# Will this change to a Trainium2 kernel pass its check?

The kernel runs 3 model parts in a row (fnetl, yuan, dsdec) on the 8 cores of one Trainium2 chip. It is written with Tile and Bass and kept as a source tree under src/, which a build step joins into one file. The check builds it, runs it in the instruction-level simulator with the race detector on, and compares the outputs with a reference. The source before the change passes.

## The change

~~~diff
--- a/src/dsdec/stage_attend.py
+++ b/src/dsdec/stage_attend.py
@@ -2,7 +2,7 @@
 from src.common.constants import BLOCKS
 from src.common.layout import cols
 from src.dsdec import new_token
-from src.dsdec.config import KC, MINE, SCALE, TILES
+from src.dsdec.config import KC, MINE, TILES
 ACTF, ALU, AX, BF = mybir.ActivationFunctionType, mybir.AluOpType, mybir.AxisListType, mybir.dt.bfloat16
 ROWS = 96
 def scores(kit):
@@ -29,19 +29,17 @@
     nc, a, pe, act, dve = kit.nc, kit.arena, kit.pe, kit.act, kit.dve
     stat = a["STAT"]
     top, total = stat[:ROWS, 16:19], stat[:ROWS, 24:27]
-    best, low, whole, rate = (stat[:ROWS, 32 + j : 33 + j] for j in range(4))
+    low, whole, rate = (stat[:ROWS, 32 + j : 33 + j] for j in range(3))
     banks = [a.bank(0, 512, rows=ROWS), a.bank(1, 512, rows=ROWS), a.bank(2, 1, rows=ROWS)]
     for i, bank in enumerate(banks):
         pe.hold(nc.vector, counts[i])
         dve.tick(nc.vector.tensor_reduce(top[:, i : i + 1], bank, AX.X, ALU.max))
     dve.chain()
-    dve.tick(nc.vector.tensor_reduce(best, top, AX.X, ALU.max))
-    dve.chain()
-    dve.hold(nc.scalar, dve.tick(nc.vector.tensor_scalar_mul(low, best, -SCALE)))
+    dve.hold(nc.scalar, dve.tick(nc.vector.tensor_reduce(low, top, AX.X, ALU.max, negate=True)))
     done = []
     for i, bank in enumerate(banks):
         cols = slice(512 * i, 512 * i + 512) if i < 2 else slice(1024, 1025)
-        ins = nc.scalar.activation(a["PR"][:ROWS, cols], bank, ACTF.Exp, bias=low, scale=SCALE, accum_out=total[:, i : i + 1])
+        ins = nc.scalar.activation(a["PR"][:ROWS, cols], bank, ACTF.Exp, bias=low, accum_out=total[:, i : i + 1])
         done.append(act.tick(ins))
     act.hold(nc.vector, done[2])
     dve.tick(nc.vector.tensor_reduce(whole, total, AX.X, ALU.add))
--- a/src/dsdec/stage_queries.py
+++ b/src/dsdec/stage_queries.py
@@ -1,6 +1,6 @@
 from concourse import mybir
 from src.dsdec import small_norm
-from src.dsdec.config import B, DOWN, KC, KD, LAST
+from src.dsdec.config import B, DOWN, KC, KD, LAST, SCALE
 ACTF = mybir.ActivationFunctionType
 def contract(kit, out, weights, first, count, moving):
     for k in range(KD):
@@ -29,16 +29,16 @@
             for k in range(KC):
                 ins = nc.tensor.matmul(latent[:, k, :], a["WUKT"][:, head, 128 * k : 128 * k + 128], a["QB"][:, head, :], start=True, stop=True)
             line, engine = (dve, nc.vector) if head else (act, nc.scalar)
-            copy = nc.vector.tensor_copy if head else nc.scalar.copy
+            scaled = nc.vector.tensor_scalar_mul if head else nc.scalar.mul
             pe.hold(engine, pe.tick(ins))
             out = a["QS"][:, :, 0:24].rearrange("p s (k b h) -> p k s b h", k=KC, h=2)[:, :, :, :, head]
-            line.tick(copy(out, by_owner(latent)))
+            line.tick(scaled(out, by_owner(latent), SCALE))
         turned = a.bank(4, 2 * B, rows=64).rearrange("p (h t) -> p h t", h=2)
         for head in range(2):
             ins = nc.tensor.matmul(turned[:, head, :], a["M3"][:64, 0:64], a["QB"][:64, 2 + head, :], start=True, stop=True)
         pe.hold(nc.scalar, pe.tick(ins))
         out = a["QS"][:64, :, 24:30].rearrange("p s (b h) -> p h s b", h=2)
-        act.tick(nc.scalar.copy(out, by_owner(turned)))
+        act.tick(nc.scalar.mul(out, by_owner(turned), SCALE))
         s.ends(pe, *a.get("SQ3", "ONES_B", "H3T", "WQ3", "WKV", "WUKT", "QB", "M3"))
         s.ends(act, *a.get("GX", "SQ3", "LNR", "EPS", "QB", "QS"))
         s.ends(dve, *a.get("GX", "HT3", "H3T", "LNR", "VECB", "QS"))
--- a/src/yuan/attend.py
+++ b/src/yuan/attend.py
@@ -1,72 +1,118 @@
 from concourse import mybir
 from src.common.constants import CAUSAL
-from src.yuan.config import SCALE, T, TT
-from src.yuan.project import place_of
+from src.yuan.config import T, TT
+from src.yuan.project import Projection, keys, queries
 ACTF, ALU, AX = mybir.ActivationFunctionType, mybir.AluOpType, mybir.AxisListType
-SCORES = ((7, 0, 1), (4, 5, 6))
-TURNED, MIXED = (2, 3), (7, 4)
-def softmax(kit, head, scored):
+SCORES = ((4, 5, 6), (7, 0, 1))
+TURNED, MIXED = (5, 6), (2, 3)
+STARTS = (0, 320, 520)
+class Head:
+    def __init__(self, kit, head):
+        self.kit, self.head = kit, head
+        stat = kit.arena["STAT"][:, 16 + 16 * head : 32 + 16 * head]
+        self.low, self.total, self.rate = (stat[:, 3 * j : 3 * j + 3] for j in range(3))
+        self.scored, self.found, self.raised, self.scaled = [], [], [], []
+    def weights(self, i):
+        first, rows = TT[i]
+        return self.kit.arena["P"][:rows, self.head, i, : first + rows]
+    def score(self):
+        kit, nc, a = self.kit, self.kit.nc, self.kit.arena
+        k, q, ident = keys(kit, self.head), queries(kit, self.head), a["CB"]
+        for i, (first, rows) in enumerate(TT):
+            s = a.bank(SCORES[self.head][i], first + rows, rows=rows)
+            nc.tensor.matmul(s, q[:, first : first + rows], k[:, : first + rows], start=True, stop=False)
+            causal = ident[:rows, CAUSAL : CAUSAL + rows]
+            ins = nc.tensor.matmul(s[:, first : first + rows], ident[:rows, :rows], causal, start=False, stop=True)
+            self.scored.append(kit.pe.tick(ins))
+    def maxima(self):
+        kit, nc = self.kit, self.kit.nc
+        for i, (first, rows) in enumerate(TT):
+            kit.pe.hold(nc.vector, self.scored[i])
+            s = kit.arena.bank(SCORES[self.head][i], first + rows, rows=rows)
+            self.found.append(kit.dve.tick(nc.vector.tensor_reduce(self.low[:rows, i : i + 1], s, AX.X, ALU.max, negate=True)))
+    def exponentials(self):
+        kit, nc = self.kit, self.kit.nc
+        for i, (first, rows) in enumerate(TT):
+            kit.dve.hold(nc.scalar, self.found[i])
+            s = kit.arena.bank(SCORES[self.head][i], first + rows, rows=rows)
+            ins = nc.scalar.activation(
+                self.weights(i), s, ACTF.Exp, bias=self.low[:rows, i : i + 1], accum_out=self.total[:rows, i : i + 1]
+            )
+            self.raised.append(kit.act.tick(ins))
+    def normalise(self):
+        kit, nc = self.kit, self.kit.nc
+        for i, (_, rows) in enumerate(TT):
+            kit.act.hold(nc.vector, self.raised[i])
+            kit.dve.tick(nc.vector.reciprocal(self.rate[:rows, i : i + 1], self.total[:rows, i : i + 1]))
+        for i, (_, rows) in enumerate(TT):
+            kit.dve.hold(nc.vector, kit.dve.n - 2 + i if i == 0 else kit.dve.n)
+            w = self.weights(i)
+            self.scaled.append(kit.dve.tick(nc.vector.tensor_scalar_mul(w, w, self.rate[:rows, i : i + 1])))
+    def turn(self):
+        kit, nc, a = self.kit, self.kit.nc, self.kit.arena
+        flat = a.bank(TURNED[self.head], 600, dtype=mybir.dt.bfloat16)
+        for i, (first, rows) in enumerate(TT):
+            kit.dve.hold(nc.tensor, self.scaled[i])
+            for j in range(i + 1):
+                at, cols = STARTS[j] + first - TT[j][0], TT[j][1]
+                block = a["P"][:rows, self.head, i, TT[j][0] : TT[j][0] + cols]
+                ins = nc.tensor.transpose(flat[:cols, at : at + rows], block, a["CB"][:rows, :rows])
+        return kit.pe.tick(ins)
+    def turned_leave(self, full, line, engine):
+        kit, a = self.kit, self.kit.arena
+        copy = kit.nc.scalar.copy if line is kit.act else kit.nc.vector.tensor_copy
+        flat = a.bank(TURNED[self.head], 600, dtype=mybir.dt.bfloat16)
+        kit.pe.hold(engine, full)
+        for j, (first, rows) in enumerate(TT):
+            ins = copy(a["PTT"][:rows, self.head, j, : T - first], flat[:rows, STARTS[j] : STARTS[j] + T - first])
+        return line.tick(ins)
+    def mix(self):
+        a, out = self.kit.arena, self.kit.arena.bank(MIXED[self.head], T)
+        for j, (first, rows) in enumerate(TT):
+            v = a["V"][:rows, j, 128 * self.head : 128 * self.head + 128]
+            ins = self.kit.nc.tensor.matmul(out[:, first:], v, a["PTT"][:rows, self.head, j, : T - first], start=j == 0, stop=j == 2)
+        return self.kit.pe.tick(ins)
+def run(kit, s):
     nc, a, pe, act, dve = kit.nc, kit.arena, kit.pe, kit.act, kit.dve
-    stat = a["STAT"][:, 16 + 16 * head : 32 + 16 * head]
-    top, low, total, rate = (stat[:, 3 * j : 3 * j + 3] for j in range(4))
-    counts = []
-    for i, (first, rows) in enumerate(TT):
-        pe.hold(nc.vector, scored[i])
-        s = a.bank(SCORES[head][i], first + rows, rows=rows)
-        dve.tick(nc.vector.tensor_reduce(top[:rows, i : i + 1], s, AX.X, ALU.max))
-        dve.chain()
-        n = dve.tick(nc.vector.tensor_scalar_mul(low[:rows, i : i + 1], top[:rows, i : i + 1], -SCALE))
-        dve.hold(nc.scalar, n)
-        p = a["P"][:rows, head, i, : first + rows]
-        ins = nc.scalar.activation(p, s, ACTF.Exp, bias=low[:rows, i : i + 1], scale=SCALE, accum_out=total[:rows, i : i + 1])
-        counts.append(act.tick(ins))
-    out = []
-    for i, (first, rows) in enumerate(TT):
-        act.hold(nc.vector, counts[i])
-        dve.tick(nc.vector.reciprocal(rate[:rows, i : i + 1], total[:rows, i : i + 1]))
-        dve.chain()
-        p = a["P"][:rows, head, i, : first + rows]
-        out.append(dve.tick(nc.vector.tensor_scalar_mul(p, p, rate[:rows, i : i + 1])))
-    return out
-def run(kit, turned, v_done):
-    nc, a, pe, act, dve = kit.nc, kit.arena, kit.pe, kit.act, kit.dve
-    ident, probs, mixed = a["CB"], [], []
-    for line, count in v_done:
+    p, heads = Projection(kit), [Head(kit, 0), Head(kit, 1)]
+    p.raw(0)
+    p.raw(1)
+    p.turn(0)
+    p.raw(2)
+    p.turn(1)
+    p.raw(3)
+    s.ends(pe, *a.get("GZ", "WK", "WQ"))
+    p.turn(2)
+    act.hold(nc.tensor, p.turned[1])
+    heads[0].score()
+    heads[0].maxima()
+    heads[0].exponentials()
+    p.turn(3)
+    act.hold(nc.tensor, p.turned[3])
+    dve.hold(nc.tensor, p.products[3])
+    heads[1].score()
+    heads[1].maxima()
+    kit.pool.hold(nc.tensor, p.by_block)
+    full = [p.values(0), p.values(1)]
+    act.hold(nc.tensor, heads[0].raised[0])
+    full.append(p.values(2))
+    s.ends(pe, *a.get("GZC", "WV"))
+    heads[0].normalise()
+    heads[1].exponentials()
+    p.values_leave(0, full[0], act, nc.scalar)
+    p.values_leave(1, full[1], dve, nc.vector)
+    p.values_leave(2, full[2], dve, nc.vector)
+    act.hold(nc.tensor, heads[0].raised[1])
+    turned = heads[0].turned_leave(heads[0].turn(), act, nc.scalar)
+    heads[1].normalise()
+    act.hold(nc.tensor, turned)
+    for line, count in p.values_out:
         line.hold(nc.tensor, count)
-    act.hold(nc.tensor, turned[-1])
-    for head in range(2):
-        k, q = a["QK"][:, place_of("WK", head), :], a["QK"][:, place_of("WQ", head), :]
-        scored = []
-        for i, (first, rows) in enumerate(TT):
-            s = a.bank(SCORES[head][i], first + rows, rows=rows)
-            nc.tensor.matmul(s, q[:, first : first + rows], k[:, : first + rows], start=True, stop=False)
-            ins = nc.tensor.matmul(
-                s[:, first : first + rows], ident[:rows, :rows], ident[:rows, CAUSAL : CAUSAL + rows], start=False, stop=True
-            )
-            scored.append(pe.tick(ins))
-        probs.append(softmax(kit, head, scored))
-    for head in range(2):
-        flat = a.bank(TURNED[head], 600, dtype=mybir.dt.bfloat16)
-        starts = (0, 320, 520)
-        for i, (first, rows) in enumerate(TT):
-            dve.hold(nc.tensor, probs[head][i])
-            for j in range(i + 1):
-                at, cols = starts[j] + first - TT[j][0], TT[j][1]
-                p = a["P"][:rows, head, i, TT[j][0] : TT[j][0] + cols]
-                ins = nc.tensor.transpose(flat[:cols, at : at + rows], p, ident[:rows, :rows])
-        line, engine = (act, nc.scalar) if head else (dve, nc.vector)
-        copy = nc.scalar.copy if head else nc.vector.tensor_copy
-        pe.hold(engine, pe.tick(ins))
-        for j, (first, rows) in enumerate(TT):
-            ins = copy(a["PTT"][:rows, head, j, : T - first], flat[:rows, starts[j] : starts[j] + T - first])
-        line.hold(nc.tensor, line.tick(ins))
-        out = a.bank(MIXED[head], T)
-        for j, (first, rows) in enumerate(TT):
-            ins = nc.tensor.matmul(
-                out[:, first:], a["V"][:rows, j, 128 * head : 128 * head + 128], a["PTT"][:rows, head, j, : T - first],
-                start=j == 0, stop=j == 2,
-            )
-        pe.hold(nc.scalar, pe.tick(ins))
-        mixed.append(act.tick(nc.scalar.copy(a["MIX"][:, head, :], out)))
-    return mixed
+    mixed = heads[0].mix()
+    turned = heads[1].turned_leave(heads[1].turn(), dve, nc.vector)
+    pe.hold(nc.scalar, mixed)
+    act.tick(nc.scalar.copy(a["MIX"][:, 0, :], a.bank(MIXED[0], T)))
+    dve.hold(nc.tensor, turned)
+    pe.hold(nc.scalar, heads[1].mix())
+    return act.tick(nc.scalar.copy(a["MIX"][:, 1, :], a.bank(MIXED[1], T)))
 
--- a/src/yuan/project.py
+++ b/src/yuan/project.py
@@ -1,60 +1,58 @@
 from concourse import mybir
 from src.common.constants import TURN_Y
-from src.yuan.config import KZ, T, TT
+from src.yuan.config import KZ, SCALE, T, TT
 MULT = mybir.AluOpType.mult
 ORDER = (("WK", 0), ("WQ", 0), ("WK", 1), ("WQ", 1))
-RAW, TURNED, V_BANKS = (0, 1), (2, 3), (4, 5, 6)
-def place_of(name, head):
-    return ORDER.index((name, head))
-def run(kit):
-    nc, a, pe, act, dve, pool = kit.nc, kit.arena, kit.pe, kit.act, kit.dve, kit.pool
-    z = a["GZ"][:].rearrange("p r (k t) -> p r k t", k=KZ)
-    products, turned, v_done = [], [], []
-    def raw(j):
-        name, head = ORDER[j]
+RAW, TURNED, VALUES = (0, 1), (2, 3), (2, 3, 4)
+class Projection:
+    def __init__(self, kit):
+        self.kit, a = kit, kit.arena
+        self.z = a["GZ"][:].rearrange("p r (k t) -> p r k t", k=KZ)
+        self.products, self.turns, self.turned, self.values_out = [], [], [], []
+        by_block = a["GZC"][:].rearrange("p k (r t) -> p k r t", r=8)
+        self.by_block = kit.pool.tick(kit.nc.gpsimd.tensor_copy(by_block, self.z.rearrange("p r k t -> p k r t")))
+    def raw(self, j):
+        kit, (name, head) = self.kit, ORDER[j]
+        nc, a, pe, dve = kit.nc, kit.arena, kit.pe, kit.dve
         if j >= 2:
-            dve.hold(nc.tensor, products[j - 2])
+            dve.hold(nc.tensor, self.products[j - 2])
         out = a.bank(RAW[j % 2], T)
         for k in range(KZ):
-            ins = nc.tensor.matmul(out, a[name][:, k, 128 * head : 128 * head + 128], z[:, :, k, :], start=k == 0, stop=k == KZ - 1)
+            w = a[name][:, k, 128 * head : 128 * head + 128]
+            ins = nc.tensor.matmul(out, w, self.z[:, :, k, :], start=k == 0, stop=k == KZ - 1)
         pe.hold(nc.vector, pe.tick(ins))
         if j >= 2:
-            pe.hold(nc.vector, turn_counts[j - 2])
+            pe.hold(nc.vector, self.turns[j - 2])
         ab = a["AB"][:, j % 2]
         nc.vector.tensor_tensor(ab[:, 0, :], out, a["COS2"][:], MULT)
-        products.append(dve.tick(nc.vector.tensor_tensor(ab[:, 1, :], out, a["SIN2"][:], MULT)))
-    turn_counts = []
-    def turn(j):
+        self.products.append(dve.tick(nc.vector.tensor_tensor(ab[:, 1, :], out, a["SIN2"][:], MULT)))
+    def turn(self, j):
+        kit = self.kit
+        nc, a, pe, act, dve = kit.nc, kit.arena, kit.pe, kit.act, kit.dve
         if j >= 2:
-            act.hold(nc.tensor, turned[j - 2])
-        dve.hold(nc.tensor, products[j])
+            act.hold(nc.tensor, self.turned[j - 2])
+        dve.hold(nc.tensor, self.products[j])
         out, ab = a.bank(TURNED[j % 2], T), a["AB"][:, j % 2]
         nc.tensor.matmul(out, a["CB"][:, :128], ab[:, 0, :], start=True, stop=False)
         ins = nc.tensor.matmul(out, a["CB"][:, TURN_Y : TURN_Y + 128], ab[:, 1, :], start=False, stop=True)
-        turn_counts.append(pe.tick(ins))
-        pe.hold(nc.scalar, turn_counts[j])
-        turned.append(act.tick(nc.scalar.copy(a["QK"][:, j, :], out)))
-    by_block = pool.tick(nc.gpsimd.tensor_copy(a["GZC"][:].rearrange("p k (r t) -> p k r t", r=8), z.rearrange("p r k t -> p k r t")))
-    def values(i):
-        first, count = TT[i]
-        out = a.bank(V_BANKS[i], 256, rows=count)
+        self.turns.append(pe.tick(ins))
+        pe.hold(nc.scalar, self.turns[j])
+        scale = SCALE if ORDER[j][0] == "WQ" else 1.0
+        self.turned.append(act.tick(nc.scalar.mul(a["QK"][:, j, :], out, scale)))
+    def values(self, i):
+        kit, (first, count) = self.kit, TT[i]
+        out = kit.arena.bank(VALUES[i], 256, rows=count)
         for k in range(KZ):
-            ins = nc.tensor.matmul(out, a["GZC"][:, k, first : first + count], a["WV"][:, k, :], start=k == 0, stop=k == KZ - 1)
-        line, engine = (act, nc.scalar) if i == 1 else (dve, nc.vector)
-        pe.hold(engine, pe.tick(ins))
-        copy = nc.scalar.copy if line is act else nc.vector.tensor_copy
-        v_done.append((line, line.tick(copy(a["V"][:count, i, :], out))))
-    raw(0)
-    raw(1)
-    turn(0)
-    raw(2)
-    turn(1)
-    raw(3)
-    turn(2)
-    pool.hold(nc.tensor, by_block)
-    values(0)
-    turn(3)
-    values(1)
-    values(2)
-    return turned, v_done
+            z = kit.arena["GZC"][:, k, first : first + count]
+            ins = kit.nc.tensor.matmul(out, z, kit.arena["WV"][:, k, :], start=k == 0, stop=k == KZ - 1)
+        return kit.pe.tick(ins)
+    def values_leave(self, i, full, line, engine):
+        kit, count = self.kit, TT[i][1]
+        copy = kit.nc.scalar.copy if line is kit.act else kit.nc.vector.tensor_copy
+        kit.pe.hold(engine, full)
+        self.values_out.append((line, line.tick(copy(kit.arena["V"][:count, i, :], kit.arena.bank(VALUES[i], 256, rows=count)))))
+def keys(kit, head):
+    return kit.arena["QK"][:, ORDER.index(("WK", head)), :]
+def queries(kit, head):
+    return kit.arena["QK"][:, ORDER.index(("WQ", head)), :]
 
--- a/src/yuan/stage_attention.py
+++ b/src/yuan/stage_attention.py
@@ -1,22 +1,20 @@
 from src.common import evacuate
 from src.common.layout import cols
-from src.yuan import attend, project
+from src.yuan import attend
 from src.yuan.config import KD, ROWS
 def run(kit):
     nc, a, pe, act, dve = kit.nc, kit.arena, kit.pe, kit.act, kit.dve
     with kit.section("yuan_attention") as s:
         kit.warm(5, 7)
-        turned, v_done = project.run(kit)
+        mixed = attend.run(kit, s)
         kit.stream.feed(40, after=(pe, 2))
-        s.ends(pe, *a.get("GZ", "GZC", "WK", "WQ", "WV"))
         s.ends(kit.pool, *a.get("GZ", "GZC"))
-        mixed = attend.run(kit, turned, v_done)
-        act.hold(nc.tensor, mixed[-1])
+        act.hold(nc.tensor, mixed)
         def product(m, out):
             for h in range(2):
                 ins = nc.tensor.matmul(out, a["WO"][:, h, cols(m)], a["MIX"][:, h, :], start=h == 0, stop=h == 1)
             return ins
-        evacuate.by_receiver(kit, s, KD, (0, 1, 2, 3, 5, 6), product, per_part=8, tokens=ROWS)
+        evacuate.by_receiver(kit, s, KD, (4, 7, 0, 1, 5, 6), product, per_part=8, tokens=ROWS)
         s.ends(pe, *a.get("AB", "QK", "V", "P", "PTT", "MIX", "WO", "CB", "ONES_B"))
         s.ends(act, *a.get("QK", "V", "P", "PTT", "MIX", "STAT"))
         s.ends(dve, *a.get("AB", "COS2", "SIN2", "V", "P", "PTT", "STAT"))
~~~

## Review

The first question is which files make up src/, and where the kit, the arena, the lines with hold, tick and chain, and the yuan and dsdec configurations lie.

~~~text
$ wc -l src/*
    1 src/NAME
  206 src/build.py
   33 src/common/arena.py
   54 src/common/constants.py
   19 src/common/evacuate.py
   40 src/common/exchange.py
   13 src/common/fold.py
   23 src/common/kit.py
   12 src/common/layout.py
   13 src/common/lines.py
   45 src/common/norm.py
  132 src/common/plan.py
   27 src/common/section.py
   50 src/common/stream.py
   24 src/dsdec/config.py
   29 src/dsdec/loads.py
   27 src/dsdec/new_token.py
   14 src/dsdec/small_norm.py
  108 src/dsdec/stage_attend.py
   50 src/dsdec/stage_cache.py
   47 src/dsdec/stage_ffn.py
   24 src/dsdec/stage_finish.py
   26 src/dsdec/stage_out.py
   45 src/dsdec/stage_queries.py
   13 src/fnetl/config.py
   66 src/fnetl/dft.py
   16 src/fnetl/loads.py
   96 src/fnetl/stage_ffn.py
   41 src/fnetl/stage_norm.py
   29 src/fnetl/stage_rows.py
    5 src/main.py
   78 src/schedule.py
   71 src/yuan/attend.py
   19 src/yuan/config.py
   20 src/yuan/enter.py
   24 src/yuan/loads.py
   35 src/yuan/prepare.py
   59 src/yuan/project.py
   23 src/yuan/stage_attention.py
   57 src/yuan/stage_ffn.py
   29 src/yuan/stage_finish.py
   39 src/yuan/stage_norm.py
 1782 total
~~~

The list shows src/common with kit.py, lines.py, arena.py, section.py, stream.py, evacuate.py and plan.py, and src/yuan and src/dsdec with the changed files. The next question is what lines.py says that hold, tick and chain do, since every new wait in the change relies on them.

~~~text
$ cat -n src/common/lines.py | sed -n '1,13p'
1	class Line:
2	    def __init__(self, tc, engine, name):
3	        self.engine = engine
4	        self.sem = tc.alloc_semaphore(f"line_{name}")
5	        self.n = 0
6	    def tick(self, instruction):
7	        instruction.then_inc(self.sem, 1)
8	        self.n += 1
9	        return self.n
10	    def hold(self, engine, count=None):
11	        engine.wait_ge(self.sem, self.n if count is None else count)
12	    def chain(self):
13	        self.engine.wait_ge(self.sem, self.n)
~~~

lines.py shows that tick adds one and hold waits for at least a count. The list shows section.py with 27 lines. The question is what ends() records and what it does at the point of the call, since the change moves the ends of GZ, WK, WQ, GZC and WV into attend.run.

~~~text
$ cat -n src/common/section.py | sed -n '1,27p'
1	class Section:
2	    def __init__(self, kit, name):
3	        self.kit, self.done = kit, {}
4	        self.guard = kit.tc.tile_critical(name=name, done=self.done)
5	    def __enter__(self):
6	        for line in self.kit.lines:
7	            line.n = 0
8	        self.kit.arena.touched.clear()
9	        self.kit.arena.used.clear()
10	        self.kit.stream.enter(self)
11	        self.guard.__enter__()
12	        return self
13	    def ends(self, line, *tensors):
14	        self.at(line.sem, line.n, tensors)
15	    def ends_all(self, *lines):
16	        for line in lines:
17	            self.ends(line, *(self.kit.arena.banks[i] for i in sorted(self.kit.arena.touched)))
18	    def at(self, sem, value, tensors):
19	        self.done.setdefault((sem, value), []).extend(t[:] for t in tensors)
20	    def __exit__(self, *exc):
21	        listed = {t.name for tensors in self.done.values() for t in tensors}
22	        missing = {name for name in self.kit.arena.used if self.kit.arena.placed[name].name not in listed}
23	        assert exc[0] or not missing, f"done= leaves out {sorted(missing)}: the section would drain"
24	        for line in self.kit.lines:
25	            if line.n:
26	                self.at(line.sem, line.n, ())
27	        return self.guard.__exit__(*exc)
~~~

section.py lines 13 to 19 show that ends() records a semaphore and its count at the call, and lines 5 to 7 that each section restarts the counts. Among the hazards named by the change is the new bank order (4, 7, 0, 1, 5, 6) in evacuate.by_receiver. The question is which waits evacuate.py puts ahead of each bank's reuse.

~~~text
$ cat -n src/common/evacuate.py | sed -n '1,19p'
1	from src.common import fold
2	def by_receiver(kit, s, blocks, banks, product, *, per_part, tokens):
3	    nc, a, pe = kit.nc, kit.arena, kit.pe
4	    left = []
5	    for m in range(blocks):
6	        bank = banks[m % len(banks)]
7	        if m >= len(banks):
8	            line, count = left[m - len(banks)]
9	            line.hold(nc.tensor, count)
10	        out = a.bank(bank, 8 * tokens)
11	        ins = product(m, out)
12	        line, engine = (kit.dve, nc.vector) if m % 2 else (kit.act, nc.scalar)
13	        copy = nc.vector.tensor_copy if m % 2 else nc.scalar.copy
14	        pe.hold(engine, pe.tick(ins))
15	        part = fold.part_view(kit, m // per_part, per_part)
16	        left.append((line, line.tick(copy(part[:, :, m % per_part, :], out.rearrange("p (s t) -> p s t", s=8)))))
17	        if m % per_part == per_part - 1:
18	            s.ends(kit.act, a[f"OUT{m // per_part}"])
19	            s.ends(kit.dve, a[f"OUT{m // per_part}"])
~~~

Among the hazards to settle are bank reuse in PSUM, AB and QK waits, the DVE self-ordering in normalise, the early ends of GZ, WK, WQ, GZC and WV, and the scale fold in dsdec. The question is what the dsdec score stage does with the new token, starting with stage_attend.py.

~~~text
$ cat -n src/dsdec/stage_attend.py | sed -n '1,75p'
1	from concourse import mybir
2	from src.common.constants import BLOCKS
3	from src.common.layout import cols
4	from src.dsdec import new_token
5	from src.dsdec.config import KC, MINE, SCALE, TILES
6	ACTF, ALU, AX, BF = mybir.ActivationFunctionType, mybir.AluOpType, mybir.AxisListType, mybir.dt.bfloat16
7	ROWS = 96
8	def scores(kit):
9	    nc, a, pe = kit.nc, kit.arena, kit.pe
10	    counts = []
11	    for half in range(2):
12	        cols = slice(512 * half, 512 * half + 512)
13	        for k in range(KC + 1):
14	            for b in range(MINE):
15	                q, keys = (a["QP"][:, k, b, :], a["LATT"][:, k, b, cols]) if k < KC else (a["QP"][:64, k, b, :], a["ROTT"][:64, b, cols])
16	                out = a.bank(half, 512)[32 * b : 32 * b + 32, :]
17	                ins = nc.tensor.matmul(out, q, keys, start=k == 0, stop=k == KC)
18	        counts.append(pe.tick(ins))
19	    return counts
20	def new_score(kit):
21	    nc, a, pe = kit.nc, kit.arena, kit.pe
22	    for b in range(MINE):
23	        for k in range(KC + 1):
24	            rows = 128 if k < KC else 64
25	            out = a.bank(2, 1)[32 * b : 32 * b + 32, :]
26	            ins = nc.tensor.matmul(out, a["QP"][:rows, k, b, :], a["LNT"][:rows, k, b : b + 1], start=k == 0, stop=k == KC)
27	    return pe.tick(ins)
28	def softmax(kit, counts):
29	    nc, a, pe, act, dve = kit.nc, kit.arena, kit.pe, kit.act, kit.dve
30	    stat = a["STAT"]
31	    top, total = stat[:ROWS, 16:19], stat[:ROWS, 24:27]
32	    best, low, whole, rate = (stat[:ROWS, 32 + j : 33 + j] for j in range(4))
33	    banks = [a.bank(0, 512, rows=ROWS), a.bank(1, 512, rows=ROWS), a.bank(2, 1, rows=ROWS)]
34	    for i, bank in enumerate(banks):
35	        pe.hold(nc.vector, counts[i])
36	        dve.tick(nc.vector.tensor_reduce(top[:, i : i + 1], bank, AX.X, ALU.max))
37	    dve.chain()
38	    dve.tick(nc.vector.tensor_reduce(best, top, AX.X, ALU.max))
39	    dve.chain()
40	    dve.hold(nc.scalar, dve.tick(nc.vector.tensor_scalar_mul(low, best, -SCALE)))
41	    done = []
42	    for i, bank in enumerate(banks):
43	        cols = slice(512 * i, 512 * i + 512) if i < 2 else slice(1024, 1025)
44	        ins = nc.scalar.activation(a["PR"][:ROWS, cols], bank, ACTF.Exp, bias=low, scale=SCALE, accum_out=total[:, i : i + 1])
45	        done.append(act.tick(ins))
46	    act.hold(nc.vector, done[2])
47	    dve.tick(nc.vector.tensor_reduce(whole, total, AX.X, ALU.add))
48	    dve.chain()
49	    dve.tick(nc.vector.reciprocal(rate, whole))
50	    fresh = dve.tick(nc.vector.tensor_scalar_mul(a["PD"][:ROWS, :], a["CB"][:ROWS, BLOCKS : BLOCKS + 3], a["PR"][:ROWS, 1024:1025]))
51	    return done, fresh, rate
52	def context(kit, done, fresh):
53	    nc, a, pe, act, dve = kit.nc, kit.arena, kit.pe, kit.act, kit.dve
54	    ident, prt = a["CB"], a["PRT"]
55	    moved = []
56	    for half in range(2):
57	        act.hold(nc.tensor, done[half])
58	        turned = a.bank(3 + half, 4 * ROWS, dtype=BF)
59	        for t in range(4):
60	            at = 128 * (4 * half + t)
61	            ins = nc.tensor.transpose(turned[:, ROWS * t : ROWS * t + ROWS], a["PR"][:ROWS, at : at + 128], ident[:ROWS, :ROWS])
62	        line, engine = (act, nc.scalar) if half else (dve, nc.vector)
63	        copy = nc.scalar.copy if half else nc.vector.tensor_copy
64	        pe.hold(engine, pe.tick(ins))
65	        moved.append((line, line.tick(copy(prt[:, 4 * half : 4 * half + 4, :].rearrange("p t r -> p (t r)"), turned))))
66	    dve.hold(nc.tensor, fresh)
67	    last = a.bank(5, ROWS, rows=MINE, dtype=BF)
68	    pe.hold(nc.vector, pe.tick(nc.tensor.transpose(last, a["PD"][:ROWS, :], ident[:ROWS, :ROWS])))
69	    moved.append((dve, dve.tick(nc.vector.tensor_copy(prt[:MINE, TILES, :], last))))
70	    for t in range(TILES + 1):
71	        if t % 4 == 0:
72	            line, count = moved[t // 4]
73	            line.hold(nc.tensor, count)
74	        for b in range(MINE):
75	            out = a.bank(6, 512)[32 * b : 32 * b + 32, :]
~~~

stage_attend.py shows scores built from QP and LNT, with QP not yet traced to GQ. The dsdec scale moves from the softmax into QS. The question is whether new_token.py writes or reads scores through QS or through another path that the new scale misses.

~~~text
$ cat -n src/dsdec/new_token.py | sed -n '1,27p'
1	from concourse import mybir
2	from src.common.layout import cols
3	from src.dsdec.config import DOWN, KC, LATENT, MINE
4	ACTF, ALU, BF = mybir.ActivationFunctionType, mybir.AluOpType, mybir.dt.bfloat16
5	def run(kit, rows_bank, turned_bank, key_bank):
6	    nc, a, pe, act, dve = kit.nc, kit.arena, kit.pe, kit.act, kit.dve
7	    ident, stat = a["CB"], a["STAT"]
8	    rows = a.bank(rows_bank, 576, rows=MINE, dtype=BF)
9	    for r in range(8):
10	        ins = nc.tensor.transpose(rows[:, DOWN * r : DOWN * r + DOWN], a["GQ"][:DOWN, r, 30:33], ident[:DOWN, :DOWN])
11	    pe.hold(nc.scalar, pe.tick(ins))
12	    total, log, rate = (stat[:MINE, 48 + j : 49 + j] for j in range(3))
13	    act.tick(nc.scalar.activation(a["DR"][:MINE, :LATENT], rows[:, :LATENT], ACTF.Square, accum_out=total))
14	    act.chain()
15	    act.tick(nc.scalar.activation(log, total, ACTF.Ln, bias=a["EPS"][:MINE], scale=1.0 / LATENT))
16	    act.chain()
17	    act.hold(nc.vector, act.tick(nc.scalar.activation(rate, log, ACTF.Exp, scale=-0.5)))
18	    lat = a["LNB"][:MINE, :]
19	    dve.hold(nc.tensor, dve.tick(nc.vector.scalar_tensor_tensor(lat, rows[:, :LATENT], rate, a["GCR"][:, :], ALU.mult, ALU.mult)))
20	    turned = a.bank(turned_bank, 4 * KC, dtype=BF)
21	    for k in range(KC):
22	        nc.tensor.transpose(turned[:, 4 * k : 4 * k + 3], a["LNB"][:MINE, cols(k)], ident[:MINE, :MINE])
23	    key = a.bank(key_bank, MINE, rows=64)
24	    ins = nc.tensor.matmul(key, a["M3S"][:DOWN, :], a["GQ"][:DOWN, 7, 30:33], start=True, stop=True)
25	    pe.hold(nc.vector, pe.tick(ins))
26	    nc.vector.tensor_copy(a["LNT"][:, 0:KC, :], turned.rearrange("p (k b) -> p k b", b=4)[:, :, 0:3])
27	    return dve.tick(nc.vector.tensor_copy(a["LNT"][:64, KC, :], key))
~~~

The scale is applied to QS in stage_queries.py. The question is what else writes QS there, in which order, and whether each write stays scaled exactly once.

~~~text
$ cat -n src/dsdec/stage_queries.py | sed -n '1,45p'
1	from concourse import mybir
2	from src.dsdec import small_norm
3	from src.dsdec.config import B, DOWN, KC, KD, LAST
4	ACTF = mybir.ActivationFunctionType
5	def contract(kit, out, weights, first, count, moving):
6	    for k in range(KD):
7	        ins = kit.nc.tensor.matmul(out, weights[:, k, first : first + count], moving[:, k, :], start=k == 0, stop=k == KD - 1)
8	    return ins
9	def by_owner(block, b=3):
10	    return block.rearrange("p k (s b) -> p k s b", b=b)
11	def run(kit):
12	    nc, a, pe, act, dve = kit.nc, kit.arena, kit.pe, kit.act, kit.dve
13	    with kit.section("dsdec_queries") as s:
14	        x3, h = a["GX"][:, LAST, :].rearrange("p (m t) -> p m t", m=KD), a["H3T"]
15	        squared = act.tick(nc.scalar.activation(a["SQ3"][:], x3, ACTF.Square))
16	        dve.hold(nc.tensor, small_norm.run(kit, x3, "dsdec_g_a", a.bank(7, B), squared=squared))
17	        heads = a.bank(0, 4 * B).rearrange("p (j t) -> p j t", j=4)
18	        for j, (first, count) in enumerate(((0, 128), (192, 128), (128, 64), (320, 64))):
19	            ins = contract(kit, heads[:count, j, :], a["WQ3"], first, count, h)
20	        pe.hold(nc.scalar, pe.tick(ins))
21	        nc.scalar.copy(a["QB"][:, 0:2, :], heads[:, 0:2, :])
22	        raw = act.tick(nc.scalar.copy(a["QB"][:64, 2:4, :], heads[:64, 2:4, :]))
23	        down = a.bank(1, B, rows=DOWN)
24	        pe.hold(nc.vector, pe.tick(contract(kit, down, a["WKV"], 0, DOWN, h)))
25	        dve.tick(nc.vector.tensor_copy(a["QS"][:DOWN, :, 30:33], down.rearrange("p (s b) -> p s b", b=3)))
26	        act.hold(nc.tensor, raw)
27	        for head in range(2):
28	            latent = a.bank(2 + head, KC * B).rearrange("p (k t) -> p k t", k=KC)
29	            for k in range(KC):
30	                ins = nc.tensor.matmul(latent[:, k, :], a["WUKT"][:, head, 128 * k : 128 * k + 128], a["QB"][:, head, :], start=True, stop=True)
31	            line, engine = (dve, nc.vector) if head else (act, nc.scalar)
32	            copy = nc.vector.tensor_copy if head else nc.scalar.copy
33	            pe.hold(engine, pe.tick(ins))
34	            out = a["QS"][:, :, 0:24].rearrange("p s (k b h) -> p k s b h", k=KC, h=2)[:, :, :, :, head]
35	            line.tick(copy(out, by_owner(latent)))
36	        turned = a.bank(4, 2 * B, rows=64).rearrange("p (h t) -> p h t", h=2)
37	        for head in range(2):
38	            ins = nc.tensor.matmul(turned[:, head, :], a["M3"][:64, 0:64], a["QB"][:64, 2 + head, :], start=True, stop=True)
39	        pe.hold(nc.scalar, pe.tick(ins))
40	        out = a["QS"][:64, :, 24:30].rearrange("p s (b h) -> p h s b", h=2)
41	        act.tick(nc.scalar.copy(out, by_owner(turned)))
42	        s.ends(pe, *a.get("SQ3", "ONES_B", "H3T", "WQ3", "WKV", "WUKT", "QB", "M3"))
43	        s.ends(act, *a.get("GX", "SQ3", "LNR", "EPS", "QB", "QS"))
44	        s.ends(dve, *a.get("GX", "HT3", "H3T", "LNR", "VECB", "QS"))
45	        s.ends_all(pe, act, dve)
~~~

new_token.py reads GQ columns 30 to 32 and stage_queries.py scales QS columns 0 to 29 in the change, leaving 30 to 32 as they were. The question is how the rest of stage_attend.py and its run use the counts and rate.

~~~text
$ cat -n src/dsdec/stage_attend.py | sed -n '74,108p'
74	        for b in range(MINE):
75	            out = a.bank(6, 512)[32 * b : 32 * b + 32, :]
76	            if t < TILES:
77	                p, lat = prt[:, t, 32 * b : 32 * b + 32], a["LAT"][:, b, t, :]
78	            else:
79	                p, lat = prt[:MINE, t, 32 * b : 32 * b + 32], a["LNB"][:MINE, :]
80	            ins = nc.tensor.matmul(out, p, lat, start=t == 0, stop=t == TILES)
81	    return pe.tick(ins)
82	def run(kit):
83	    nc, a, pe, act, dve = kit.nc, kit.arena, kit.pe, kit.act, kit.dve
84	    with kit.section("dsdec_attend") as s:
85	        got = a["GQ"][:, :, 0:30].rearrange("p r (k h) -> p k r h", h=2)
86	        queries = a["QP"][:, :, :, 0:16].rearrange("p k b (r h) -> p (k b) r h", h=2)
87	        placed = dve.tick(nc.vector.tensor_copy(queries, got))
88	        dve.hold(nc.tensor, placed)
89	        counts = scores(kit)
90	        kit.stream.feed(until="WD3", after=(pe, counts[0]))
91	        dve.hold(nc.tensor, new_token.run(kit, 5, 7, 3))
92	        counts.append(new_score(kit))
93	        done, fresh, rate = softmax(kit, counts)
94	        pe.hold(nc.scalar, context(kit, done, fresh))
95	        dve.hold(nc.scalar)
96	        mixed = act.tick(nc.scalar.mul(a["CTX"][:ROWS, :], a.bank(6, 512, rows=ROWS), rate))
97	        act.hold(nc.tensor, mixed)
98	        turned = a.bank(7, KC * ROWS, dtype=BF)
99	        for k in range(KC):
100	            ins = nc.tensor.transpose(turned[:, ROWS * k : ROWS * k + ROWS], a["CTX"][:ROWS, cols(k)], a["CB"][:ROWS, :ROWS])
101	        pe.hold(nc.vector, pe.tick(ins))
102	        out = a["CS"][:].rearrange("p s (k h) -> p s k h", h=2)
103	        src = turned.rearrange("p (k r) -> p k r", r=32)[:, :, 0:16].rearrange("p k (s h) -> p s k h", h=2)
104	        dve.tick(nc.vector.tensor_copy(out, src))
105	        s.ends(pe, *a.get("QP", "LATT", "ROTT", "GQ", "CB", "LNB", "M3S", "LNT", "PR", "PD", "PRT", "LAT", "CTX"))
106	        s.ends(act, *a.get("DR", "STAT", "EPS", "PR", "PRT", "CTX"))
107	        s.ends(dve, *a.get("GQ", "QP", "LNB", "GCR", "LNT", "STAT", "PR", "PD", "PRT", "CS", "CB"))
108	        s.ends_all(pe, act, dve)
~~~

The change swaps a maximum and a multiplication by minus SCALE for tensor_reduce with negate=True. The flag may be described in the pages on the chip. The question is what docs say of negate in a reduction.

~~~text
$ grep -rnE negate docs
(library or docs, not printed)
~~~

The grep in docs pointed to engines/02b-vector-engine-microarch.md line 199, where a sign flip mask comes from the negation field. The next question is put to the rest of the sources: whether src/ already uses negate in a reduction, where SCALE is used in full, and where the CAUSAL mask value is built, since the mask is now added after the queries are scaled.

~~~text
$ grep -rnE 'negate|SCALE|CAUSAL|feed\(|TURN_Y|\.plan\(|-30000|-1e|-3e|min_inf' src
src/schedule.py:22:    kit.stream.plan(fnetl_loads.plan(kit), yuan_loads.plan(kit), dsdec_loads.plan(kit))
src/common/stream.py:21:    def feed(self, size=None, *, until=None, after=None):
src/common/constants.py:5:IDENT, TURN_Y, TURN_D, CAUSAL, BLOCKS = 0, 128, 256, 384, 512
src/common/constants.py:20:        t[(e + 64) % 128, TURN_Y + e] = -1.0 if e < 64 else 1.0
src/common/constants.py:23:    t[:, CAUSAL : CAUSAL + 128] = np.triu(np.full((128, 128), MASKED), 1)
src/fnetl/stage_rows.py:13:        kit.stream.feed(until="WK")
src/fnetl/stage_ffn.py:84:        kit.stream.feed(until="WV", after=(pe, 2))
src/fnetl/stage_ffn.py:85:        kit.stream.feed(24)
src/dsdec/config.py:9:SCALE = 0.072168784
src/dsdec/stage_attend.py:5:from src.dsdec.config import KC, MINE, SCALE, TILES
src/dsdec/stage_attend.py:40:    dve.hold(nc.scalar, dve.tick(nc.vector.tensor_scalar_mul(low, best, -SCALE)))
src/dsdec/stage_attend.py:44:        ins = nc.scalar.activation(a["PR"][:ROWS, cols], bank, ACTF.Exp, bias=low, scale=SCALE, accum_out=total[:, i : i + 1])
src/dsdec/stage_attend.py:90:        kit.stream.feed(until="WD3", after=(pe, counts[0]))
src/yuan/config.py:9:SCALE = 0.088388348
src/yuan/project.py:2:from src.common.constants import TURN_Y
src/yuan/project.py:33:        ins = nc.tensor.matmul(out, a["CB"][:, TURN_Y : TURN_Y + 128], ab[:, 1, :], start=False, stop=True)
src/yuan/stage_ffn.py:27:                kit.stream.feed(until="WO3", after=(pe, pe.tick(ins)))
src/yuan/stage_ffn.py:43:        kit.stream.feed(32, after=(pe, full))
src/yuan/stage_attention.py:10:        kit.stream.feed(40, after=(pe, 2))
src/yuan/stage_finish.py:16:                kit.stream.feed(9, after=(pe, full))
src/yuan/attend.py:2:from src.common.constants import CAUSAL
src/yuan/attend.py:3:from src.yuan.config import SCALE, T, TT
src/yuan/attend.py:18:        n = dve.tick(nc.vector.tensor_scalar_mul(low[:rows, i : i + 1], top[:rows, i : i + 1], -SCALE))
src/yuan/attend.py:21:        ins = nc.scalar.activation(p, s, ACTF.Exp, bias=low[:rows, i : i + 1], scale=SCALE, accum_out=total[:rows, i : i + 1])
src/yuan/attend.py:44:                s[:, first : first + rows], ident[:rows, :rows], ident[:rows, CAUSAL : CAUSAL + rows], start=False, stop=True
~~~

src/dsdec/config.py line 9 and src/yuan/config.py line 9 hold the two scales. The question is what lines 188 to 215 of 02b-vector-engine-microarch.md, to which the grep in docs pointed, say of negate.

~~~text
$ cat -n docs/trainium-docs/engines/02b-vector-engine-microarch.md | sed -n '186,216p'
(library or docs, not printed)
~~~

The mask at src/common/constants.py line 23 comes from MASKED, whose value is not printed yet. It is now added to scaled scores and no longer multiplied by SCALE. The question is what value MASKED has.

~~~text
$ grep -rnE MASKED src
src/common/constants.py:6:MASKED = -float(2**100)
src/common/constants.py:23:    t[:, CAUSAL : CAUSAL + 128] = np.triu(np.full((128, 128), MASKED), 1)
~~~

MASKED is minus 2**100, and the microarch page gives negate a sign mask without its place. The question is whether the check agrees that the waits, banks and scales hold.

## Verdict

1. The change folds SCALE into QK and QS, uses negate=True, interleaves projection with attention and reassigns banks. lines.py keeps hold as wait_ge on one engine's counter.
2. Banks 2 and 3: values(0) and values(1) follow the wait on turned[3], after turned[2] on ACT. mix reuses both after the values_out waits.
3. Bank 4: values(2) waits for raised[0], which itself waited for found[0]. Bank 5 waits for raised[1]. Bank 6 waits for the later ACT count turned. Banks 0 and 1 wait for products[3].
4. evacuate.py writes 4, 7, 0, 1, 5, 6 without a first wait. values_out frees 4, the final ACT count frees 7, 0, 1 and 5, and the DVE count turned frees 6.
5. AB waits on turns[j-2]. In normalise the DVE waits cover each reciprocal. Program orders of PE, ACT and DVE show no cycle.
6. Early ends() counts follow the last PE reads of GZ, WK, WQ, GZC and WV. GZ is also ended on the pool count.
7. dsdec: stage_queries.py scales QS columns 0:30, stage_attend.py line 85 reads GQ 0:30, and new_token.py reads 30:33, unscaled.
8. Weightiest and open: negate. Negating before the maximum would give inf against MASKED. The docs read do not settle it. Negating the result is likely, so the kernel likely passes. The path from QS to GQ and the operand dimension limit were not read.

Forecast: passes.

## The check

~~~text
tile_stack_fnetl_yuan_dsdec.py: 40 modules, 1657 lines
Relative error of output 0 in the simulator: 2.731e-03
Relative error of output 1 in the simulator: 6.253e-03
Relative error of output 2 in the simulator: 6.827e-03
1 passed
~~~

## What the pass rests on

The check passed with errors of 2.731e-03, 6.253e-03 and 6.827e-03, which fits the waits, banks and scales but does not by itself show why. On ACT, turned[3] follows the exponentials of head 0, so its wait also covers raised[0] and raised[1]. The question is how the kernel ends without the wait for turned[3].

The wait for p.turned[3] keeps PE from heads[1].score() until ACT has written queries QK[3] and, earlier in its order, keys QK[2]. It also lets values(0) and values(1) take banks 2 and 3 after ACT has read them. The remaining DVE wait, products[3], covers banks 0 and 1. Without the ACT wait PE should reach the score of head 1 ahead of the ACT write to QK[3].

~~~diff
--- a/src/yuan/attend.py
+++ b/src/yuan/attend.py
@@ -88,7 +88,6 @@
     heads[0].maxima()
     heads[0].exponentials()
     p.turn(3)
-    act.hold(nc.tensor, p.turned[3])
     dve.hold(nc.tensor, p.products[3])
     heads[1].score()
     heads[1].maxima()
~~~

The check should fail with a bad read of QK by a PE matmul in heads[1].score(). A RaceCondition on QK is the less likely ending.

~~~text
tile_stack_fnetl_yuan_dsdec.py: 40 modules, 1656 lines
E   concourse.bass_interp.WorkerRaceCondition: Worker process crashed during simulation: 1 (exit code 1), 2 (exit code 1), 3 (exit code 1), 4 (exit code 1), 5 (exit code 1), 6 (exit code 1), 7 (exit code 1), 8 (exit code 1)
E   Worker 1 raised bass_rust.RaceCondition: Single-core race (core 0)
E   READ(timed_kernel/QK_1244) without proper synchronization with prior op WRITE(timed_kernel/QK_1244) which is Activation instruction #77, but this READ is only synchronized with Activation instructions through #76.
E   Prior Instruction I-1282 : ACT Activation wait:S[line_pe]>=37 out=[dt.bfloat16@timed_kernel/QK_1244_set+640:[[1280, 128], [1, 320]]] in=[dt.float32@bank2_set:[[512, 128], [1, 320]], 0, 1, 0] func=ActivationFunctionType.Identity  update:S[line_act]++1 layer=timed_kernel
E   Current Instruction I-1310 :  PE Matmult wait:S[line_dve]>=64 out=[dt.float32@bank7_set:[[512, 120], [1, 120]]] in=[dt.bfloat16@timed_kernel/QK_1244_set+640:[[1280, 128], [1, 120]], dt.bfloat16@timed_kernel/QK_1244_set+960:[[1280, 128], [1, 120]]] start_tensor_calc=True stop_tensor_calc=False tile_size=(128, 128) tile_position=(0, 0)  layer=timed_kernel
E   Prior WRITE AP: PhysicalAccessPattern(ap=[[1280, 128], [1, 320]], offset=640, dtype=dt.bfloat16, dynamic_ap_info=None, memref='timed_kernel/QK_1244', memsetref='timed_kernel/QK_1244_set', shape_register=None, bass_ap=None)
E   Current READ AP: PhysicalAccessPattern(ap=[[1280, 128], [1, 120]], offset=640, dtype=dt.bfloat16, dynamic_ap_info=None, memref='timed_kernel/QK_1244', memsetref='timed_kernel/QK_1244_set', shape_register=None, bass_ap=None)
E   Shadow view of prior WRITE:710
E   Shadow view of current READ:716
E   Prior Instruction Traceback:
E     File "test_sim_stack_fnetl_yuan_dsdec.py", line 1161, in test_tile_stack_fnetl_yuan_dsdec
E       _rtest()
E     File "test_sim_stack_fnetl_yuan_dsdec.py", line 867, in test_tile_stack_fnetl_yuan_dsdec
E       _ret = tile_stack_fnetl_yuan_dsdec_kernel(tc, ins, outs)
E     File "src/main.py:5, in tile_stack_fnetl_yuan_dsdec_kernel
E       schedule__run(tc, ins, outs)
E     File "src/schedule.py:24, in schedule__run
E       schedule__yuan(kit)
E     File "src/schedule.py:46, in schedule__yuan
E       yuan_stage_attention__run(kit)
E     File "src/yuan/stage_attention.py:9, in yuan_stage_attention__run
E       mixed = yuan_attend__run(kit, s)
E     File "src/yuan/attend.py:85, in yuan_attend__run
E       p.turn(2)
E     File "src/yuan/project.py:41, in turn
E       self.turned.append(act.tick(nc.scalar.mul(a["QK"][:, j, :], out, scale)))
E   Current Instruction Traceback:
E     File "test_sim_stack_fnetl_yuan_dsdec.py", line 1161, in test_tile_stack_fnetl_yuan_dsdec
E       _rtest()
E     File "test_sim_stack_fnetl_yuan_dsdec.py", line 867, in test_tile_stack_fnetl_yuan_dsdec
E       _ret = tile_stack_fnetl_yuan_dsdec_kernel(tc, ins, outs)
E     File "src/main.py:5, in tile_stack_fnetl_yuan_dsdec_kernel
E       schedule__run(tc, ins, outs)
E     File "src/schedule.py:24, in schedule__run
E       schedule__yuan(kit)
E     File "src/schedule.py:46, in schedule__yuan
E       yuan_stage_attention__run(kit)
E     File "src/yuan/stage_attention.py:9, in yuan_stage_attention__run
E       mixed = yuan_attend__run(kit, s)
E     File "src/yuan/attend.py:92, in yuan_attend__run
...
E     File "src/yuan/attend.py:23, in score
E       nc.tensor.matmul(s, q[:, first : first + rows], k[:, : first + rows], start=True, stop=False)
E   caused by RuntimeError: in instruction I-1310: OpDebugInfo(OpDebugInfoData { op_name: None, tensorizer_id: None, filename: Some("tile_stack_fnetl_yuan_dsdec.py"), lineno: Some(1328), bass_funcname: Some("yuan_attend__Head.score"), kernel_name: Some("test_tile_stack_fnetl_yuan_dsdec:timed_kernel"), 
E   (The other workers' errors are in this exception's `raised`, and on stderr.)
1 failed
~~~

## Why

In src/yuan/attend.py, PE waits on line_act for p.turned[3] before heads[1].score(). ACT writes QK[2], the keys of head 1, before QK[3], the queries, so that one count covers both. The changed kernel passed; with only this wait removed it failed with a RaceCondition on QK at offset 640, which is QK[2]: the write from p.turn(2) was Activation instruction #77, and PE was synchronized only through #76. The runs do not isolate the bank reuse, the early ends() calls, negate=True or the moved scales.

The try failed at the forecast matmul, but the forecast slipped in expecting the missing order to show as a bad read; the message was the race detector's.

In these runs, the head 1 scores held where PE first waited for ACT's last QK write, and raced where that wait was gone.

Read before the verdict: src/common/lines.py:1-13, src/common/section.py:1-27, src/common/evacuate.py:1-19, src/dsdec/stage_attend.py:1-75, src/dsdec/new_token.py:1-27, src/dsdec/stage_queries.py:1-45, src/dsdec/stage_attend.py:74-108, docs/trainium-docs/engines/02b-vector-engine-microarch.md:186-216.
